# Will this change to a Trainium2 kernel pass its check?

The kernel runs 3 model parts in a row (tinystar, lstm, stablelm) on the 8 cores of one Trainium2 chip. It is written with Tile and Bass and kept as a source tree under src/, which a build step joins into one file. The check builds it, runs it in the instruction-level simulator with the race detector on, and compares the outputs with a reference. The source before the change passes.

## The change

~~~diff
--- a/src/duet.py
+++ b/src/duet.py
@@ -40,21 +40,21 @@
     def pieces(self):
         low, high = (0, 1), (2, 3)
         return (
-            (self.pump(2), self.second_drive, self.own_inputs(0), self.by_step(2), self.by_step(3), self.drive(1, low)),
-            (self.pump(2), self.own_inputs(1), self.drive(1, high), self.turn(5)),
-            (self.pump(2), self.project(0), self.first_rows, self.by_step(4), self.by_step(5), self.drive(2, low)),
-            (self.pump(2), self.own_inputs(2), self.drive(2, high), self.statistics, self.turn(5)),
-            (self.pump(2), self.by_step(6), self.by_step(7), self.drive(3, low), self.turned),
-            (self.pump(2), self.own_inputs(3), self.drive(3, high), self.qkv(0), self.turn(3)),
-            (self.pump(2), self.project(1), self.qkv(1)),
-            (self.pump(2), self.project(2), self.qkv(2), self.rotate),
+            (self.pump(2), self.second_drive, self.own_inputs(0), self.turn(3)),
+            (self.pump(2), self.by_step(2), self.by_step(3), self.own_inputs(1), self.drive(1, low), self.drive(1, high), self.turn(1)),
+            (self.pump(2), self.by_step(4), self.project(0), self.first_rows, self.turn(4)),
+            (self.pump(2), self.by_step(5), self.own_inputs(2), self.drive(2, low), self.drive(2, high), self.statistics, self.turn(1)),
+            (self.pump(2), self.turned, self.by_step(6), self.qkv(0), self.turn(1)),
+            (self.pump(2), self.by_step(7), self.own_inputs(3), self.drive(3, low), self.drive(3, high), self.turn(1)),
+            (self.pump(2), self.project(1), self.qkv(1), self.turn(1)),
+            (self.pump(2), self.project(2), self.qkv(2), self.rotate, self.turn(1)),
         )
     def sends(self):
         ls, sl, gather = self.ls, self.sl, self.exchange.gather
         inputs = lambda n: lambda: start.send_inputs(ls, self.exchange, n)
         rows = lambda i: lambda: self.outputs.rows(self.exchange, ls, i)
         tokens = lambda: self.outputs.tokens(self.exchange, ls)
-        return ((inputs(4),), (inputs(5),), (lambda: gather(sl.x[:], ls.first[:]), inputs(6)), (inputs(7),), (rows(0),), (), (rows(1),),
+        return ((inputs(2), inputs(3)), (inputs(4),), (lambda: gather(sl.x[:], ls.first[:]), inputs(5)), (inputs(6),), (inputs(7), rows(0)), (), (rows(1),),
                 (rows(2), tokens))
     def run(self, x, outputs):
         self.outputs = outputs
--- a/src/lstm/config.py
+++ b/src/lstm/config.py
@@ -5,5 +5,5 @@
 GATES = (0, 1, 3, 2)
 IN, FORGET, OUT, CELL = range(4)
 PITCH = 256
-EARLY = 4
+EARLY = 2
 
--- a/src/lstm/start.py
+++ b/src/lstm/start.py
@@ -21,9 +21,9 @@
         s.done(s.dve, p.y0, arena.pairs[3])
         s.done(s.pe, p.y0, c.ident, arena.pairs[3])
     for n in range(EARLY):
-        send_inputs(p, exchange, n, hold=n == 1)
-def send_inputs(p, exchange, n, hold=False):
-    exchange.gather(p.xt[n][:], p.xsend[:, n].rearrange("p f b -> p (f b)"), hold=hold)
+        send_inputs(p, exchange, n)
+def send_inputs(p, exchange, n):
+    exchange.gather(p.xt[n][:], p.xsend[:, n].rearrange("p f b -> p (f b)"))
 def start_state(lanes, arena, c, p):
     nc = lanes.nc
     with Section(lanes, "start_state") as s:
~~~

## Review

The diff reorders pieces, moves the sends and lowers EARLY from 4 to 2 while dropping the hold argument. This look reads src/duet.py, the file of the first hunk: how are pump, turn, drive, own_inputs, by_step, turned and the sends driven, and in what order do they run?

~~~text
$ cat -n src/duet.py | sed -n '1,80p'
1	from src.common import norm
2	from src.common.order import Section
3	from src.common.types import Act
4	from src.lstm import cell, project, start, steps
5	from src.stablelm import attend, heads, load, output
6	class Duet:
7	    def __init__(self, lanes, arena, c, ls, sl, keys, stream, exchange):
8	        self.lanes, self.arena, self.c, self.ls, self.sl, self.stream, self.exchange = lanes, arena, c, ls, sl, stream, exchange
9	        self.keys = keys
10	        self.own = [lanes.dma(f"own{i}") for i in range(5)]
11	    def turn(self, n):
12	        return lambda s: self.keys.turn(s, n)
13	    def pump(self, n):
14	        return lambda s: self.stream.pump(s, n)
15	    def drive(self, i, quarters, step=(0, 1)):
16	        return lambda s: cell.drive(s, self.arena, self.c, self.ls, i, quarters, step)
17	    def second_drive(self, s):
18	        s.pe.wait(s.dve, s.dve.n)
19	        self.drive(0, range(4), (1,))(s)
20	    def by_step(self, n):
21	        return lambda s: s.give(("inputs", n // 2), s.dve, cell.by_step(s, s.dve, self.ls, n // 2, n % 2))
22	    def own_inputs(self, i):
23	        def piece(s):
24	            s.sp.wait(s.dve, s.dve.n)
25	            project.own_columns(s, self.c, self.ls, i, self.own[i])
26	        return piece
27	    def project(self, i):
28	        return lambda s: project.pair(s, self.arena, self.c, self.ls, i, 7)
29	    def first_rows(self, s):
30	        project.first_rows(s, self.arena, self.c, self.ls, 6)
31	    def statistics(self, s):
32	        heads.statistics(s, self.sl)
33	        load.own_input(s, self.c, self.sl, self.own[4])
34	    def turned(self, s):
35	        heads.turned(s, self.arena, self.c, self.sl)
36	    def qkv(self, part):
37	        return lambda s: heads.project(s, self.arena, self.c, self.sl, part)
38	    def rotate(self, s):
39	        heads.rotate(s, self.sl)
40	    def pieces(self):
41	        low, high = (0, 1), (2, 3)
42	        return (
43	            (self.pump(2), self.second_drive, self.own_inputs(0), self.by_step(2), self.by_step(3), self.drive(1, low)),
44	            (self.pump(2), self.own_inputs(1), self.drive(1, high), self.turn(5)),
45	            (self.pump(2), self.project(0), self.first_rows, self.by_step(4), self.by_step(5), self.drive(2, low)),
46	            (self.pump(2), self.own_inputs(2), self.drive(2, high), self.statistics, self.turn(5)),
47	            (self.pump(2), self.by_step(6), self.by_step(7), self.drive(3, low), self.turned),
48	            (self.pump(2), self.own_inputs(3), self.drive(3, high), self.qkv(0), self.turn(3)),
49	            (self.pump(2), self.project(1), self.qkv(1)),
50	            (self.pump(2), self.project(2), self.qkv(2), self.rotate),
51	        )
52	    def sends(self):
53	        ls, sl, gather = self.ls, self.sl, self.exchange.gather
54	        inputs = lambda n: lambda: start.send_inputs(ls, self.exchange, n)
55	        rows = lambda i: lambda: self.outputs.rows(self.exchange, ls, i)
56	        tokens = lambda: self.outputs.tokens(self.exchange, ls)
57	        return ((inputs(4),), (inputs(5),), (lambda: gather(sl.x[:], ls.first[:]), inputs(6)), (inputs(7),), (rows(0),), (), (rows(1),),
58	                (rows(2), tokens))
59	    def run(self, x, outputs):
60	        self.outputs = outputs
61	        lanes, arena, c, ls, sl = self.lanes, self.arena, self.c, self.ls, self.sl
62	        start.turned(lanes, arena, c, ls, x, self.exchange)
63	        with Section(lanes, "wait") as s:
64	            self.keys.turn(s, 4)
65	        start.start_state(lanes, arena, c, ls)
66	        for n, (pieces, sends) in enumerate(zip(self.pieces(), self.sends())):
67	            steps.run(lanes, arena, c, ls, n, self.exchange, self.turn(5), pieces, sends)
68	            if n == 3:
69	                norm.power(lanes, c, sl, self.exchange.cc.last_trigger)
70	        with Section(lanes, "queries") as s:
71	            s.act.mark(lanes.nc.scalar.activation(c.spark[:], c.minus_half[:], Act.Exp))
72	            s.done(s.act, c.spark, c.minus_half)
73	            self.stream.pump(s, len(self.stream.loads) - self.stream.sent)
74	            heads.spread(s, self.arena, self.c, self.sl)
75	        self.decode()
76	        outputs.rows(self.exchange, ls, 3)
77	        outputs.store_tokens()
78	        for i in range(4):
79	            outputs.store_rows(i)
80	        for half in range(2):
~~~

src/duet.py shows the order: start.turned, a turn of 4, start_state, then eight steps.run rounds that each receive self.turn(5), pieces and sends. What remains open is how steps.run places them. This look searches the uses of gather, hold and the "inputs" order key named at line 21: where do they lie?

~~~text
$ grep -rnE 'gather|hold|"inputs"|EARLY|xsend|\bxt\b|steps\.run|\.give\(|\.take\(|def turn|def pump' src
src/duet.py:11:    def turn(self, n):
src/duet.py:13:    def pump(self, n):
src/duet.py:21:        return lambda s: s.give(("inputs", n // 2), s.dve, cell.by_step(s, s.dve, self.ls, n // 2, n % 2))
src/duet.py:34:    def turned(self, s):
src/duet.py:53:        ls, sl, gather = self.ls, self.sl, self.exchange.gather
src/duet.py:57:        return ((inputs(4),), (inputs(5),), (lambda: gather(sl.x[:], ls.first[:]), inputs(6)), (inputs(7),), (rows(0),), (), (rows(1),),
src/duet.py:67:            steps.run(lanes, arena, c, ls, n, self.exchange, self.turn(5), pieces, sends)
src/duet.py:81:            self.exchange.gather(sl.mixall[half][:].rearrange("p r u b -> p r (u b)"), sl.mixt[half][:].rearrange("p u b -> p (u b)"))
src/duet.py:85:            self.exchange.gather(sl.y2all[half][rows], sl.y2[rows])
src/duet.py:105:            d.take(0)
src/duet.py:106:            d.take(1)
src/duet.py:109:            d.take(2)
src/duet.py:110:            d.take(3)
src/outputs.py:12:        exchange.gather(self.y0[:, :, :], ls.y0[:])
src/outputs.py:14:        exchange.gather(self.y1[i][:, :, :], ls.y1[i][:].rearrange("b t u -> b (t u)"))
src/tinystar/layers.py:7:        exchange.gather(p.kvall[l][:], p.kv[:])
src/tinystar/start.py:28:    gap = arena.region("act", skip=36 * 1024).take("gap", [P, 2 * P], F32)
src/tinystar/project.py:47:            s.give(2 + n, lane)
src/tinystar/project.py:62:        queries(s, arena, p, l, p.slots.take(), tiles)
src/tinystar/plan.py:7:        self.x = [act.take(f"ts_x{h}", [P, D // 2], F32) for h in range(2)]
src/tinystar/plan.py:8:        self.kvall = [act.take("ts_kvall0", [P, 8, P], BF16)]
src/tinystar/plan.py:9:        self.wkv = [act.take("ts_wkv0", [P, KT, P], BF16)]
src/tinystar/plan.py:11:        self.kvall.append(act.take("ts_kvall1", [P, 8, P], BF16))
src/tinystar/plan.py:12:        self.wkv.append(act.take("ts_wkv1", [P, KT, P], BF16))
src/tinystar/plan.py:13:        self.xn = act.take("ts_xn", [P, D], BF16)
src/tinystar/plan.py:14:        self.ht = act.take("ts_ht", [P, KT, P], BF16)
src/tinystar/plan.py:15:        self.qt = act.take("ts_qt", [P, GROUPS, 512], BF16)
src/tinystar/plan.py:16:        self.kt = act.take("ts_kt", [P, JT, P], BF16)
src/tinystar/plan.py:17:        self.kv = act.take("ts_kv", [P, P], BF16)
src/tinystar/plan.py:18:        self.vrow = act.take("ts_vrow", [P, JT, P], BF16)
src/tinystar/plan.py:19:        self.vt = act.take("ts_vt", [P, JT, E], BF16)
src/tinystar/plan.py:20:        self.st = act.take("ts_st", [P, 2, 6], F32)
src/tinystar/plan.py:21:        self.mv = act.take("ts_mv", [P, 2], F32)
src/tinystar/plan.py:22:        self.rstd = act.take("ts_rstd", [P, 1], F32)
src/tinystar/plan.py:23:        self.top = act.take("ts_top", [P, 12], BF16)
src/tinystar/plan.py:24:        self.pt = [act.take(f"ts_pt{i}", [P, 512], BF16) for i in range(4)]
src/tinystar/plan.py:25:        self.ones = act.take("ts_ones", [P, E], BF16)
src/tinystar/plan.py:26:        self.inv = act.take("ts_inv", [P, 4], F32)
src/tinystar/plan.py:27:        self.diag = act.take("ts_diag", [P, 4, P], BF16)
src/tinystar/plan.py:28:        self.wide = act.take("ts_wide", [E, 512], F32)
(151 lines in all)
~~~

The list was cut at 40 of 151 lines, so it showed duet.py line 21 giving an "inputs" key but not the remaining uses; steps.run's definition was not shown. This look reads src/lstm/steps.py, imported at duet.py line 4: how are pieces, turn and sends placed within a round?

~~~text
$ cat -n src/lstm/steps.py | sed -n '1,70p'
1	from src.common.order import Section
2	from src.lstm import cell
3	def run(lanes, arena, c, p, n, exchange, wait, pieces, after):
4	    i, t = divmod(n, 2)
5	    with Section(lanes, f"step{n}") as s:
6	        if n == 0:
7	            state = p.h0t
8	            first, ready = cell.back(s, arena, p, 0, 0, state)
9	            wait(s)
10	            ready, _ = (cell.by_step(s, s.dve, p, 0, k) for k in range(2))
11	            s.pe.wait(s.dve, ready)
12	            cell.drive(s, arena, c, p, 0, range(4), (0,))
13	            first = ready = s.pe.n
14	            s.done(s.pe, state)
15	        else:
16	            state = p.state[(n - 1) // 2]
17	            first, ready = cell.back(s, arena, p, i, t, state[:, (n - 1) % 2])
18	            s.hand(s.pe, state)
19	        cell.advance(s, arena, p, i, t, ready)
20	        s.sp.wait(s.pe, first)
21	        for piece in pieces:
22	            piece(s)
23	    exchange.gather(p.state[i][:, t], p.send[t][:])
24	    for piece in after:
25	        piece()
~~~

steps.py showed each round as one Section of cell.back, cell.advance and the pieces in order; after the Section closes come a gather of p.send into p.state at line 23 and the sends. Those lines do not show the waits inside cell.back, cell.advance and the pieces. This look opens src/lstm/cell.py, called at lines 8 to 19: how do by_step, drive, back and advance wait, and in which PSUM bytes does drive write?

~~~text
$ cat -n src/lstm/cell.py | sed -n '1,80p'
1	from src.common import moves
2	from src.common.types import P, Act, Alu
3	from src.lstm.config import CELL, FORGET, FT, IN, KT, OUT, PITCH, SEQS
4	def gates_of(arena, i):
5	    return arena.bank(2 * (i % 2), 2)
6	def fold(s, p):
7	    both = p.w_in[:, 0:2, :]
8	    s.dve.mark(s.lanes.nc.vector.tensor_tensor(both, both, p.w_in[:, FT:KT, :], Alu.add))
9	    s.done(s.dve, p.w_in)
10	def by_step(s, lane, p, i, t):
11	    src = p.xt[2 * i + t]
12	    view = src[:].rearrange("p r (f b) -> p f b r", f=FT)
13	    n = moves.copy(s, lane, p.xs[i][:, t].rearrange("p f (b r) -> p f b r", r=8), view)
14	    s.done(lane, p.xs[i], src)
15	    return n
16	def drive(s, arena, c, p, i, quarters, steps=(0, 1)):
17	    nc, gates = s.lanes.nc, gates_of(arena, i)
18	    s.claim(s.pe, ("inputs", i), ("gates", i % 2))
19	    for q in quarters:
20	        out = gates[:, q * PITCH + steps[0] * SEQS:q * PITCH + (steps[-1] + 1) * SEQS]
21	        for k in range(FT):
22	            nc.tensor.matmul(out, lhsT=p.w_in[:, k, q * P:(q + 1) * P], rhs=p.xs[i][:, steps[0]:steps[-1] + 1, k, :], start=i > 0 and q % 2 == 0 and k == 0, stop=False,
23	                             skip_group_check=True)
24	        last = nc.tensor.matmul(out, lhsT=p.b_in[:, q * P:(q + 1) * P], rhs=c.ones[:, 0:len(steps) * SEQS], start=False, stop=False,
25	                                skip_group_check=True)
26	    s.pe.mark(last)
27	    s.done(s.pe, p.w_in, p.b_in, p.xs[i], c.ones, arena.pairs[i % 2])
28	def back(s, arena, p, i, t, state):
29	    nc, gates = s.lanes.nc, gates_of(arena, i)
30	    for q in (IN, FORGET, OUT, CELL):
31	        at = q * PITCH + t * SEQS
32	        for k in range(KT):
33	            last = nc.tensor.matmul(gates[:, at:at + SEQS], lhsT=p.w_back[:, k, q * P:(q + 1) * P], rhs=state[:, k, :], start=i + t == 0 and q % 2 == 0 and k == 0,
34	                                    stop=k == KT - 1, skip_group_check=True)
35	            if q == IN and k == 0:
36	                first = s.pe.mark(last)
37	    s.done(s.pe, p.w_back, arena.pairs[i % 2])
38	    return first, s.pe.mark(last)
39	def advance(s, arena, p, i, t, ready):
40	    nc, gates = s.lanes.nc, gates_of(arena, i)
41	    view = gates.rearrange("p (q n) -> p q n", n=PITCH)[:, :, t * SEQS:(t + 1) * SEQS]
42	    old, new = p.cell[t], p.cell[1 - t]
43	    s.act.wait(s.pe, ready)
44	    sig = s.act.mark(nc.scalar.activation(p.gate[:, 0:3, :], view[:, 0:3, :], Act.Sigmoid))
45	    tan = s.act.mark(nc.scalar.activation(p.gate[:, CELL, :], view[:, CELL, :], Act.Tanh))
46	    s.give(("gates", i % 2), s.act, tan)
47	    s.hand(s.act, arena.pairs[i % 2])
48	    s.dve.wait(s.act, sig)
49	    s.dve.mark(nc.vector.tensor_tensor(p.prod[:, 1, :], p.gate[:, FORGET, :], old[:], Alu.mult))
50	    s.dve.wait(s.act, tan)
51	    s.dve.mark(nc.vector.tensor_tensor(p.prod[:, 0, :], p.gate[:, IN, :], p.gate[:, CELL, :], Alu.mult))
52	    s.dve.wait_self()
53	    n = s.dve.mark(nc.vector.tensor_tensor(new[:], p.prod[:, 0, :], p.prod[:, 1, :], Alu.add))
54	    s.act.wait(s.dve, n)
55	    n = s.act.mark(nc.scalar.activation(p.prod[:, 0, :], new[:], Act.Tanh))
56	    s.dve.wait(s.act, n)
57	    s.hand(s.act, p.gate, p.prod, new)
58	    s.dve.mark(nc.vector.tensor_tensor(p.send[t][:], p.gate[:, OUT, :], p.prod[:, 0, :], Alu.mult))
59	    s.hand(s.dve, p.send[t])
60	    s.hand(s.dve, p.gate, p.prod, *p.cell, skip=1)
~~~

The round layout from src/lstm/steps.py uses Section from src/common/order.py, imported at its line 1, together with s.hand and s.done; cell.py line 46 uses s.give. This look reads that file: what does a Section wait on for tiles that it uses, and how are give and done keyed?

~~~text
$ cat -n src/common/order.py | sed -n '1,80p'
1	class Lane:
2	    def __init__(self, engine, sem):
3	        self.engine, self.sem, self.n, self.seen = engine, sem, 0, {}
4	    def mark(self, inst, by=1):
5	        inst.then_inc(self.sem, by)
6	        self.n += by
7	        return self.n
8	    def wait(self, other, n):
9	        if n > self.seen.get(other, 0):
10	            self.engine.wait_ge(other.sem, n)
11	            self.seen[other] = n
12	    def wait_self(self):
13	        self.wait(self, self.n)
14	class Lanes:
15	    def __init__(self, tc):
16	        nc = tc.nc
17	        self.tc, self.nc = tc, nc
18	        self.pe = Lane(nc.tensor, tc.alloc_semaphore("lane_pe"))
19	        self.act = Lane(nc.scalar, tc.alloc_semaphore("lane_act"))
20	        self.dve = Lane(nc.vector, tc.alloc_semaphore("lane_dve"))
21	        self.pool = Lane(nc.gpsimd, tc.alloc_semaphore("lane_pool"))
22	        self.sp = Lane(nc.sync, None)
23	        self.dmas = []
24	    def dma(self, name):
25	        lane = Lane(None, self.tc.alloc_semaphore(name))
26	        self.dmas.append(lane)
27	        return lane
28	class Section:
29	    def __init__(self, lanes, name):
30	        self.lanes, self.name, self.keys, self.credits, self.arrivals = lanes, name, {}, {}, {}
31	        self.ends, self.hands = {}, []
32	        self.pe, self.act, self.dve, self.pool, self.sp = lanes.pe, lanes.act, lanes.dve, lanes.pool, lanes.sp
33	    def _all(self):
34	        return [self.pe, self.act, self.dve, self.pool, self.sp, *self.lanes.dmas]
35	    def __enter__(self):
36	        for lane in self._all():
37	            lane.n, lane.seen = 0, {}
38	        self.guard = self.lanes.tc.tile_critical(name=self.name, done=self.keys)
39	        self.guard.__enter__()
40	        return self
41	    def done(self, lane, *tensors):
42	        self.ends.setdefault(lane, {}).update((t.name, t) for t in tensors)
43	    def hand(self, lane, *tensors, skip=0):
44	        self.hands.append((lane, lane.n + skip, tensors))
45	    def give(self, what, lane, n=None):
46	        self.credits.setdefault(what, []).append((lane, lane.n if n is None else n))
47	    def claim(self, lane, *what):
48	        for one in what:
49	            for other, n in self.credits.pop(one, ()):
50	                lane.wait(other, n)
51	    def arrived(self, lane, tensor):
52	        for dma, n in self.arrivals.get(tensor.name, ()):
53	            lane.wait(dma, n)
54	    def load(self, lane, out, in_, *tensors, engine=None, run=None):
55	        cap = {"max_dma_last_dim": run} if run else {}
56	        n = lane.mark((engine or self.lanes.nc.sync).dma_start(out=out, in_=in_, **cap), 16)
57	        if tensors:
58	            self.done(lane, *tensors)
59	        return n
60	    def __exit__(self, *args):
61	        if args[0] is None:
62	            for lane, n, tensors in self.hands:
63	                self.keys.setdefault((lane.sem, min(n, lane.n)), []).extend(t[:] for t in tensors)
64	            for lane in self._all():
65	                if lane.n:
66	                    self.keys.setdefault((lane.sem, lane.n), []).extend(t[:] for t in self.ends.get(lane, {}).values())
67	        return self.guard.__exit__(*args)
~~~

cell.py lines 16 to 38 put drive i and back on pair i%2, and order.py lines 43 to 50 show credits local to one Section. Hazards: turned and qkv(0) now share step4; inputs(2) to inputs(7) are each sent one round later; hold is gone; keys.turn counts move; pairs and banks may collide. This look opens src/stablelm/heads.py, called at duet.py lines 32 to 39: which waits lie between turned and project?

~~~text
$ cat -n src/stablelm/heads.py | sed -n '1,70p'
1	from src.common import moves, norm
2	from src.common.types import P, Alu, Axis
3	from src.stablelm.config import BATCH, E, EPS, GROUPS, HEADS, KT, OWN, PER, ROT
4	def halves(p):
5	    x = p.x[:].rearrange("b r n -> b (r n)")
6	    return [x[:, h * 512:(h + 1) * 512] for h in range(2)]
7	def statistics(s, p):
8	    norm.stats(s, halves(p), p, EPS)
9	    s.done(s.dve, p.x)
10	def turned(s, arena, c, p):
11	    ready = [norm.centre(s, p.xn[:, h * 512:(h + 1) * 512], x, p) for h, x in enumerate(halves(p))]
12	    s.done(s.dve, p.mv, p.rstd, p.xn, p.x)
13	    for h, lane in enumerate((s.dve, s.act)):
14	        ps = arena.bank16(6 + h)
15	        n = norm.turn(s, c, 6 + h, ps, [p.xn[:, k * P:(k + 1) * P] for k in range(4 * h, 4 * h + 4)], ready[h])
16	        lane.wait(s.pe, n)
17	        for k in (*range(4 * h, 4 * h + 4), *range(8 + 4 * h, 12 + 4 * h)):
18	            i = k % 4
19	            norm.scale(s, lane, p.ht[:, k, :], ps[:, i * P:(i + 1) * P], p.vec[:, k:k + 1], p.vec[:, KT + k:KT + k + 1])
20	        s.give(6 + h, lane)
21	        s.done(lane, p.ht, p.vec, arena.pairs[3])
22	    s.done(s.pe, p.xn, c.ident, arena.pairs[3])
23	def project(s, arena, c, p, n):
24	    nc = s.lanes.nc
25	    bank, cols = 6 + n % 2, slice(n * OWN, (n + 1) * OWN)
26	    s.claim(s.pe, bank)
27	    ps = arena.bank(bank)[:, 0:OWN]
28	    for k in range(KT):
29	        nc.tensor.matmul(ps, lhsT=p.ht[:, k, :], rhs=p.w[n][:, k, :], start=k == 0, stop=False)
30	    k = s.pe.mark(nc.tensor.matmul(ps, lhsT=c.ones[:, 0:P], rhs=p.bias[:, cols], start=False, stop=True))
31	    s.give(p.w[n].name, s.pe, k)
32	    lane = s.dve if n % 2 else s.act
33	    s.give(bank, lane, moves.copy_after(s, lane, p.qkv[:, cols], ps, (s.pe, k)))
34	    s.done(s.pe, p.ht, p.w[n], p.bias, c.ones, arena.pairs[3])
35	    s.done(lane, p.qkv, arena.pairs[3])
36	def rotate(s, p):
37	    nc = s.lanes.nc
38	    x = p.qkv[:, 0:2 * OWN].rearrange("p (h t r) -> p h t r", h=2 * HEADS, r=ROT)[:, :, 0:2, :]
39	    a, b = (p.rot[:, i, :].rearrange("p (h t r) -> p h t r", t=2, r=ROT) for i in range(2))
40	    s.dve.mark(nc.vector.tensor_tensor(a, x, p.cs[:, 0:2, :].unsqueeze(1).to_broadcast([P, 2 * HEADS, 2, ROT]), Alu.mult))
41	    for t in range(2):
42	        one = p.cs[:, 2 + t:3 + t, :].to_broadcast([P, 2 * HEADS, ROT])
43	        s.dve.mark(nc.vector.tensor_tensor(b[:, :, t, :], x[:, :, 1 - t, :], one, Alu.mult))
44	    s.dve.wait_self()
45	    n = s.dve.mark(nc.vector.tensor_tensor(x, a, b, Alu.add))
46	    s.dve.wait_self()
47	    q, k = p.qkv[:, 0:OWN], p.qkv[:, OWN:2 * OWN]
48	    s.dve.mark(nc.vector.tensor_tensor(k, q, k, Alu.mult))
49	    s.dve.wait_self()
50	    s.dve.mark(nc.vector.tensor_reduce(p.stat[:, 7, :], k.rearrange("p (h e) -> p h e", e=E), axis=Axis.X, op=Alu.add))
51	    s.act.wait(s.dve, n)
52	    for t in range(2):
53	        moves.copy(s, s.act, p.qd[:, :, t * E:(t + 1) * E], q.rearrange("p (h e) -> p h e", e=E))
54	    s.done(s.dve, p.qkv, p.rot, p.cs, p.stat)
55	    s.done(s.act, p.qkv, p.qd)
56	def regroup(s, p, ps, values, out, picks, rows=slice(0, P)):
57	    nc, n = s.lanes.nc, rows.stop - rows.start
58	    spread = p.conv[:, picks, 0:n].rearrange("p (c j) -> p c j", j=PER)
59	    cols = n // PER
60	    first = rows.start // PER
61	    wide = values[:, first:first + cols].unsqueeze(2).to_broadcast([P, cols, PER])
62	    k = s.dve.mark(nc.vector.tensor_tensor(spread, wide, p.place[:].unsqueeze(1).to_broadcast([P, cols, PER]), Alu.mult))
63	    s.pe.wait(s.dve, k)
64	    k = s.pe.mark(nc.tensor.matmul(ps[rows, 0:GROUPS], lhsT=p.conv[:, picks, 0:n], rhs=p.quarter[:], start=True, stop=True))
65	    k = moves.copy_after(s, s.dve, out[rows], ps[rows, 0:GROUPS], (s.pe, k))
66	    s.done(s.pe, p.conv, p.quarter)
67	    s.done(s.dve, p.conv, p.place, p.stat)
68	    return k
69	def spread(s, arena, c, p):
70	    nc = s.lanes.nc
~~~

In heads.py, turned gives credit 6 to DVE and 7 to ACT at line 20, ACT scaling half of ht, while project(0) claims only bank 6 at line 26. Whether PE waits for ACT elsewhere was not shown. This look opens src/common/norm.py, imported at heads.py line 1: do turn, scale or centre make PE wait for ACT, or order ACT before DVE?

~~~text
$ cat -n src/common/norm.py | sed -n '1,75p'
1	from contextlib import nullcontext
2	from src.common import moves
3	from src.common.types import Act, Alu
4	def stats(s, chunks, p, eps):
5	    for i, x in enumerate(chunks):
6	        s.dve.mark(s.lanes.nc.vector.bn_stats(p.st[:, i, :], x))
7	    finish_stats(s, p, eps)
8	def finish_stats(s, p, eps):
9	    nc = s.lanes.nc
10	    s.dve.wait_self()
11	    s.dve.mark(nc.vector.bn_aggr(p.mv[:], p.st[:]))
12	    s.dve.wait_self()
13	    s.dve.mark(nc.vector.tensor_scalar(p.rstd[:], p.mv[:, 1:2], eps, None, Alu.add))
14	    s.hand(s.dve, p.rstd)
15	    s.done(s.dve, p.st, p.mv)
16	def power(lanes, c, p, send=None):
17	    with lanes.tc.issue_after(send.ins) if send is not None else nullcontext():
18	        lanes.nc.gpsimd.tensor_tensor(p.rstd[:], p.rstd[:], c.minus_half[:], Alu.pow)
19	def centre(s, out, x, p):
20	    return s.dve.mark(s.lanes.nc.vector.tensor_scalar(out, x, p.mv[:, 0:1], p.rstd[:, 0:1], Alu.subtract, Alu.mult))
21	def turn(s, c, bank, ps, tiles, ready):
22	    s.claim(s.pe, bank)
23	    s.pe.wait(s.dve, ready)
24	    return moves.turn(s, c, ps, tiles)
25	def scale(s, lane, out, ps, gain, bias):
26	    nc = s.lanes.nc
27	    if lane is s.dve:
28	        return lane.mark(nc.vector.tensor_scalar(out, ps, gain, bias, Alu.mult, Alu.add))
29	    return lane.mark(nc.scalar.activation(out, ps, Act.Identity, bias=bias, scale=gain))
~~~

This look locates the code behind self.stream.pump, self.keys.turn and exchange.gather with its hold argument, all named in duet.py lines 12 to 14 and in the diff: in which files and lines do they lie, and where do xt or xsend placements stand?

~~~text
$ grep -rnE 'def (pump|turn|gather|copy|copy_after|own_columns|pair|first_rows)\(|hold|xsend|\.xt\b|self\.xs\b|Stream\(|Keys\(|\.ht = |\.w = .*sl_' src
src/duet.py:11:    def turn(self, n):
src/duet.py:13:    def pump(self, n):
src/duet.py:29:    def first_rows(self, s):
src/tinystar/plan.py:14:        self.ht = act.take("ts_ht", [P, KT, P], BF16)
src/tinystar/attend.py:61:    def turn(self, g, j):
src/schedule.py:38:    stream = Stream(lanes)
src/schedule.py:40:    keys = Keys(arena, c, sl)
src/schedule.py:41:    buffers = [*(t[:] for t in (*ts.kvall, *ls.xt, *ls.state, sl.x, *sl.mixall, *sl.y2all)), *outputs.buffers()]
src/common/norm.py:21:def turn(s, c, bank, ps, tiles, ready):
src/common/moves.py:2:def turn(s, c, out, tiles, rows=slice(0, P)):
src/common/moves.py:9:def copy(s, lane, out, in_):
src/common/moves.py:12:def copy_after(s, lane, out, in_, *counts):
src/common/stream.py:33:    def pump(self, s, n=1):
src/common/exchange.py:13:    def gather(self, every, mine, pattern="R p f -> S p R f", hold=False):
src/common/exchange.py:17:        self.cc.wait_inc(sem, inc, acquire=[every], block_collective=hold)
src/lstm/start.py:18:            moves.copy(s, lane, p.xsend[:].rearrange("p s f b -> p f s b")[:, 3 * h:3 * h + 3], src)
src/lstm/start.py:19:            s.done(lane, p.xsend)
src/lstm/start.py:24:        send_inputs(p, exchange, n, hold=n == 1)
src/lstm/start.py:25:def send_inputs(p, exchange, n, hold=False):
src/lstm/start.py:26:    exchange.gather(p.xt[n][:], p.xsend[:, n].rearrange("p f b -> p (f b)"), hold=hold)
src/lstm/project.py:5:def own_columns(s, c, p, i, lane):
src/lstm/project.py:8:def pair(s, arena, c, p, i, bank):
src/lstm/project.py:26:def first_rows(s, arena, c, p, bank):
src/lstm/cell.py:11:    src = p.xt[2 * i + t]
src/lstm/plan.py:6:        self.xt = [early.take(f"ls_xt{n}", [P, 8, FT * PER], BF16) for n in range(STEPS)]
src/lstm/plan.py:10:        self.xs = [act.take(f"ls_xs{i}", [P, 2, FT, SEQS], BF16) for i in range(4)]
src/lstm/plan.py:16:        self.xsend = act.take("ls_xsend", [P, STEPS, FT, PER], BF16)
src/stablelm/plan.py:16:        self.w = [arena.region("ring", skip=skip * KB).take(f"sl_w{n}", [P, KT, OWN], BF16) for n, skip in (("q", 0), ("k", 9), ("v", 54))]
src/stablelm/plan.py:42:        self.ht = arena.region("act", skip=26112).take("sl_ht", [P, KT, P], BF16)
src/stablelm/keys.py:9:    def turn(self, s, n, lanes=None):
~~~

norm.py gave turn a claim of the bank and a PE wait on DVE at lines 22 and 23. Grep placed sl_ht at act skip 26112 in src/stablelm/plan.py line 42, and ls_xs and ls_xsend in act too. This look reads src/lstm/plan.py: what offsets do xs and xsend get, since inputs(7) is now sent after turned?

~~~text
$ cat -n src/lstm/plan.py | sed -n '1,45p'
1	from src.common.types import BF16, F32, P
2	from src.lstm.config import FT, HID, KT, PER, SEQS, STEPS
3	class Plan:
4	    def __init__(self, arena):
5	        early = arena.region("act", skip=3072)
6	        self.xt = [early.take(f"ls_xt{n}", [P, 8, FT * PER], BF16) for n in range(STEPS)]
7	        act = arena.region("act", skip=12 * 1024)
8	        self.state = [act.take(f"ls_state{i}", [P, 2, KT, SEQS], BF16) for i in range(4)]
9	        self.h0t = act.take("ls_h0t", [P, KT, SEQS], BF16)
10	        self.xs = [act.take(f"ls_xs{i}", [P, 2, FT, SEQS], BF16) for i in range(4)]
11	        self.xown = act.take("ls_xown", [P, STEPS, SEQS], BF16)
12	        self.send = [act.take(f"ls_send{i}", [P, SEQS], BF16) for i in range(2)]
13	        self.cell = [act.take(f"ls_cell{i}", [P, SEQS], F32) for i in range(2)]
14	        self.gate = act.take("ls_gate", [P, 4, SEQS], F32)
15	        self.prod = act.take("ls_prod", [P, 2, SEQS], F32)
16	        self.xsend = act.take("ls_xsend", [P, STEPS, FT, PER], BF16)
17	        self.yt = act.take("ls_yt", [P, 2, SEQS], BF16)
18	        self.y1 = [act.take(f"ls_y1{i}", [SEQS, 2, P], BF16) for i in range(4)]
19	        self.y0 = arena.region("act", skip=46080).take("y0", [P, FT * P], BF16)
20	        const = arena.region("const", skip=11 * 1024)
21	        self.w_own = const.take("ls_w_own", [P, KT, P], BF16)
22	        self.b_in = const.take("ls_b_in", [1, 4 * P], BF16)
23	        self.b_own = const.take("ls_b_own", [P, 1], F32)
24	        raw = arena.region("raw")
25	        self.w_in = raw.take("ls_w_in", [P, KT, 4 * P], BF16)
26	        self.w_back = raw.take("ls_w_back", [P, KT, 4 * P], BF16)
27	        self.h0 = [arena.region("ring", skip=(8 + 9 * i) * 1024).take(f"ls_h0{i}", [SEQS, HID // 2], BF16) for i in range(2)]
28	        late = arena.region("ring", skip=62 * 1024)
29	        self.c0 = late.take("ls_c0", [SEQS, P], BF16)
30	        self.b_row = late.take("ls_b_row", [1, P], BF16)
31	        self.first = late.take("ls_first", [P, P], BF16)
~~~

The same grep pointed to src/stablelm/plan.py lines 16 and 42 for sl.w and sl_ht, the tile that heads.turned writes. This look reads that file: which act bytes does sl_ht take, what shapes and dtypes decide them, and which ring bytes hold sl_w?

~~~text
$ cat -n src/stablelm/plan.py | sed -n '1,60p'
1	from src.common.types import BF16, F32, P
2	from src.stablelm.config import BATCH, CHUNK, GROUPS, HALF, HEADS, KT, OWN, PER, ROT, RUN
3	KB = 1024
4	VALUES = (("ring", 18 * KB), ("ring", 27 * KB), ("ring", 36 * KB), ("ring", 45 * KB), ("raw", 0), ("ring", 0), ("ring", 54 * KB), ("raw", 8 * KB))
5	class Plan:
6	    def __init__(self, arena):
7	        const = arena.region("const", skip=14 * KB + 512)
8	        self.rows = const.take("sl_rows", [2 * KT, P], BF16)
9	        self.vec = const.take("sl_vec", [P, 2 * KT], F32)
10	        self.bias = const.take("sl_bias", [1, 3 * OWN], BF16)
11	        self.cs16 = const.take("sl_cs16", [P, 4, ROT], BF16)
12	        self.cs = const.take("sl_cs", [P, 4, ROT], F32)
13	        self.stack = const.take("sl_stack", [P, OWN // HEADS], BF16)
14	        self.place = const.take("sl_place", [P, PER], F32)
15	        self.quarter = const.take("sl_quarter", [P, GROUPS], F32)
16	        self.w = [arena.region("ring", skip=skip * KB).take(f"sl_w{n}", [P, KT, OWN], BF16) for n, skip in (("q", 0), ("k", 9), ("v", 54))]
17	        self.w_o = arena.region("ring", skip=9 * KB).take("sl_w_o", [P, KT, OWN], BF16)
18	        keys = arena.region("keys")
19	        self.keys = [keys.take(f"sl_k{i}", [P, CHUNK, RUN], BF16) for i in range(BATCH // CHUNK)]
20	        self.values = [arena.region(name, skip=skip).take(f"sl_v{i}", [P, CHUNK, RUN], BF16) for i, (name, skip) in enumerate(VALUES)]
21	        early = arena.region("act")
22	        self.x = early.take("sl_x", [P, 8, P], BF16)
23	        self.xown = early.take("sl_xown", [P, OWN], BF16)
24	        self.st = early.take("sl_st", [P, 2, 6], F32)
25	        self.mv = early.take("sl_mv", [P, 2], F32)
26	        self.rstd = early.take("sl_rstd", [P, 1], F32)
27	        self.stat = early.take("sl_stat", [P, 8, GROUPS], F32)
28	        early = arena.region("act", skip=3 * KB)
29	        self.qkv = early.take("sl_qkv", [P, 3 * OWN], F32)
30	        self.rot = early.take("sl_rot", [P, 2, 8 * 2 * ROT], F32)
31	        self.qd = early.take("sl_qd", [P, HEADS, P], BF16)
32	        self.qx = early.take("sl_qx", [P, 8, BATCH], BF16)
33	        self.y2all = [arena.region("act", skip=8 * KB).take(f"sl_y2all{i}", [P, 8, OWN], BF16) for i in range(2)]
34	        self.xn = arena.region("act", skip=43904).take("sl_xn", [P, HALF], BF16)
35	        late = arena.region("act", skip=12 * KB)
36	        self.quarters = late.take("sl_quarters", [P, GROUPS, P], F32)
37	        self.turned = late.take("sl_turned", [P, GROUPS, P], F32)
38	        self.back = late.take("sl_back", [P, GROUPS, P], BF16)
39	        self.weights = late.take("sl_weights", [P, GROUPS, P], BF16)
40	        self.px = [late.take(f"sl_px{g}", [P, 2, 8, PER], BF16) for g in range(GROUPS - 1)]
41	        self.px.append(arena.region("act", skip=43904).take("sl_px3", [P, 2, 8, PER], BF16))
42	        self.ht = arena.region("act", skip=26112).take("sl_ht", [P, KT, P], BF16)
43	        late = arena.region("act", skip=26112)
44	        self.m1 = late.take("sl_m1", [P, HEADS, P], BF16)
45	        self.mix32 = late.take("sl_mix32", [P, OWN], F32)
46	        self.mixb = late.take("sl_mixb", [P, OWN], BF16)
47	        self.mixt = [late.take(f"sl_mixt{i}", [P, 2, P // 2], BF16) for i in range(2)]
48	        self.y2 = late.take("sl_y2", [P, OWN], BF16)
49	        self.conv = late.take("sl_conv", [P, 2, P], F32)
50	        self.mixall = [late.take(f"sl_mixall{i}", [P, 8, 2, P // 2], BF16) for i in range(2)]
~~~

Grep pointed to src/common/stream.py line 33 for pump, which stands first in each piece tuple. qkv(0) moves from step5 to step4, so its weights may be loaded in the same Section. This look reads the file: which semaphore does a load use, does it wait for arrival, and does it make PE wait on ACT?

~~~text
$ cat -n src/common/stream.py | sed -n '1,60p'
1	RING = 10
2	class Load:
3	    def __init__(self, tensor, *copies, run=None):
4	        self.tensor, self.copies, self.names, self.run = tensor, copies, [tensor.name], run
5	    def over(self, *tensors):
6	        self.names += [t.name for t in tensors]
7	        return self
8	class Slots:
9	    def __init__(self, tensors):
10	        self.tensors, self.put, self.got = tensors, 0, 0
11	    def free(self, s, *tensors):
12	        s.hand(s.pe, *tensors)
13	        for t in tensors:
14	            s.give(t.name, s.pe)
15	    def load(self, view):
16	        self.put += 1
17	        t = self.tensors[(self.put - 1) % len(self.tensors)]
18	        return Load(t, (t[:], view), run=1536)
19	    def halves(self, low, high):
20	        load = self.load(low)
21	        half = load.tensor.shape[0] // 2
22	        return Load(load.tensor, (load.tensor[0:half], low), (load.tensor[half:], high), run=1536)
23	    def take(self):
24	        self.got += 1
25	        return self.tensors[(self.got - 1) % len(self.tensors)]
26	class Stream:
27	    def __init__(self, lanes):
28	        self.lanes = lanes
29	        self.rings = [lanes.dma(f"ring{i}") for i in range(RING)]
30	        self.loads, self.sent = [], 0
31	    def add(self, loads):
32	        self.loads += loads
33	    def pump(self, s, n=1):
34	        for load in self.loads[self.sent:self.sent + n]:
35	            lane = self.rings[self.sent % RING]
36	            s.sp.wait(lane, lane.n)
37	            s.claim(s.sp, *load.names)
38	            for out, in_ in load.copies:
39	                s.load(lane, out, in_, run=load.run)
40	            s.hand(lane, load.tensor)
41	            s.arrivals.setdefault(load.tensor.name, []).append((lane, lane.n))
42	            self.sent += 1
~~~

Grep pointed to src/stablelm/keys.py line 9 for turn, whose counts the diff moves. In the new step4 the turn(1) comes after qkv(0), and steps.py line 9 calls one inside step0. This look reads the file: does Keys.turn make PE wait on ACT between turned and qkv(0), and which banks and credits does it use?

~~~text
$ cat -n src/stablelm/keys.py | sed -n '1,50p'
1	from src.common import moves
2	from src.common.types import P
3	from src.stablelm.config import CHUNK
4	BLOCK = 4
5	class Keys:
6	    def __init__(self, arena, c, p):
7	        self.arena, self.c, self.p = arena, c, p
8	        self.next, self.section, self.copied = 0, None, {}
9	    def turn(self, s, n, lanes=None):
10	        if self.section is not s:
11	            self.section, self.copied = s, {}
12	        lanes = lanes or (s.dve, s.act)
13	        for q in range(self.next, self.next + n):
14	            at, ps = q * BLOCK % CHUNK, self.arena.bank16(4 + q % 2)
15	            tensor = self.p.keys[q * BLOCK // CHUNK]
16	            block = tensor[:, at:at + BLOCK, :].rearrange("p b n -> p (b n)")
17	            lane = lanes[q % len(lanes)]
18	            s.arrived(s.pe, tensor)
19	            s.claim(s.pe, 4 + q % 2)
20	            if q - 2 in self.copied:
21	                s.pe.wait(*self.copied[q - 2])
22	            k = moves.turn(s, self.c, ps, [block[:, i * P:(i + 1) * P] for i in range(8)])
23	            self.copied[q] = (lane, moves.copy_after(s, lane, block, ps, (s.pe, k)))
24	            s.give(4 + q % 2, *self.copied[q])
25	            s.give(("turned", tensor.name), *self.copied[q])
26	            s.done(s.pe, tensor, self.c.ident, self.arena.pairs[2])
27	            s.done(lane, tensor, self.arena.pairs[2])
28	        self.next += n
~~~

stream.py and keys.py showed pump waiting only on SP, and Keys.turn's own PE waits being for the key tile's loads, its bank's credits and the copy of block q-2 (keys.py 18-21), with turn(1) after qkv(0) in step4. No PE wait on ACT's ht scales stands between turned and qkv(0) on the lines read. Load order, moves.py bodies and exchange.py's hold stay unread. Question: does the check report ACT's ht write against PE's read?

## Verdict

1. The change moves qkv(0) into the step4 Section, where turned and by_step(6) already stood, moves inputs sends and keys turns, lowers EARLY to 2 and drops hold.
2. Before, turned ran in step4 and qkv(0) in step5 (duet.py 47-48). Section exit published ht under both DVE and ACT counts (heads.py 21, order.py 60-66), so a boundary stood between them.
3. Now order inside the Section comes from explicit waits. turned has DVE write ht tiles 0-3 and 8-11, ACT tiles 4-7 and 12-15 (heads.py 13-19). It gives bank 6 to DVE and 7 to ACT (line 20). project(0) claims bank 6 (25-26), so PE waits for DVE, then reads ht for each k. by_step(6) marks DVE; the keys turn comes later. ACT's writes and PE's reads are unordered: this should fire.
4. Gathers: by_step(4) to by_step(7) stand in steps 2, 3, 4 and 5, and each follows its send in the preceding round. Likely closed: steps.py 21-25 and the diff place each send before the Section that reads it, and exchange.py 17 in the grep passes acquire=[every].
5. Gates: drive 1, 2, 3 in steps 1, 3, 5 precede back in 2, 4, 6 and follow the pair's earlier round (cell.py 4-5). Closed for drive and back by PE's order, and for the earlier round by the pair handed on ACT's count (cell.py 47, order.py 60-66).
6. Open: whether sl_w for qkv(0) is loaded before step4, the keys' load order against moved turns, and hold in exchange.py. They weigh less than step 3. ACT likely finishes before PE reads, so the detector likely reports a race rather than a bad read.

Forecast: data race.

## The check

~~~text
tile_stack_tinystar_lstm_stablelm.py: 35 modules, 1531 lines
E   concourse.bass_interp.WorkerRaceCondition: Worker process crashed during simulation: 1 (exit code 1), 2 (exit code 1), 4 (exit code 1), 5 (exit code 1), 6 (exit code 1), 7 (exit code 1), 8 (exit code 1)
E   Worker 1 raised bass_rust.RaceCondition: Single-core race (core 0)
E   READ(timed_kernel/sl_ht_228) without proper synchronization with prior op WRITE(timed_kernel/sl_ht_228) which is Activation instruction #187, but this READ is only synchronized with Activation instructions through #186.
E   Prior Instruction I-2906 : ACT Activation wait:S[lane_pe]>=242 out=[dt.bfloat16@timed_kernel/sl_ht_228_set+512:[[2048, 128], [1, 128]]] in=[dt.bfloat16@banks67_set+1024:[[2048, 128], [1, 128]], dt.float32@timed_kernel/sl_vec_180_set+20:[[32, 128], [1, 1]], dt.float32@timed_kernel/sl_vec_180_set+4:[[32, 128], [1, 1]], 0] func=ActivationFunctionType.Identity  update:S[lane_act]++1 layer=timed_kernel
E   Current Instruction I-2920 :  PE Matmult out=[dt.float32@banks67_set:[[1024, 128], [1, 256]]] in=[dt.bfloat16@timed_kernel/sl_wq_187_set+1024:[[4096, 128], [1, 256]], dt.bfloat16@timed_kernel/sl_ht_228_set+512:[[2048, 128], [1, 128]]] start_tensor_calc=False stop_tensor_calc=False tile_size=(128, 128) tile_position=(0, 0)  layer=timed_kernel
E   Prior WRITE AP: PhysicalAccessPattern(ap=[[2048, 128], [1, 128]], offset=512, dtype=dt.bfloat16, dynamic_ap_info=None, memref='timed_kernel/sl_ht_228', memsetref='timed_kernel/sl_ht_228_set', shape_register=None, bass_ap=None)
E   Current READ AP: PhysicalAccessPattern(ap=[[2048, 128], [1, 128]], offset=512, dtype=dt.bfloat16, dynamic_ap_info=None, memref='timed_kernel/sl_ht_228', memsetref='timed_kernel/sl_ht_228_set', shape_register=None, bass_ap=None)
E   Shadow view of prior WRITE:1636
E   Shadow view of current READ:1636
E   Prior Instruction Traceback:
E     File "test_sim_stack_tinystar_lstm_stablelm.py", line 1161, in test_tile_stack_tinystar_lstm_stablelm
E       _rtest()
E     File "test_sim_stack_tinystar_lstm_stablelm.py", line 867, in test_tile_stack_tinystar_lstm_stablelm
E       _ret = tile_stack_tinystar_lstm_stablelm_kernel(tc, ins, outs)
E     File "src/main.py:9, in tile_stack_tinystar_lstm_stablelm_kernel
E       schedule__run(tc, ins, outs)
E     File "src/schedule.py:51, in schedule__run
E       duet__Duet(lanes, arena, c, ls, sl, keys, stream, exchange).run(ts.x, outputs)
E     File "src/duet.py:67, in run
E       lstm_steps__run(lanes, arena, c, ls, n, self.exchange, self.turn(5), pieces, sends)
E     File "src/lstm/steps.py:22, in lstm_steps__run
E       piece(s)
E     File "src/duet.py:35, in turned
E       stablelm_heads__turned(s, self.arena, self.c, self.sl)
E     File "src/stablelm/heads.py:19, in stablelm_heads__turned
E       common_norm__scale(s, lane, p.ht[:, k, :], ps[:, i * common_types__P:(i + 1) * common_types__P], p.vec[:, k:k + 1], p.vec[:, stablelm_config__KT + k:stablelm_config__KT + k + 1])
E     File "src/common/norm.py:29, in common_norm__scale
E       return lane.mark(nc.scalar.activation(out, ps, common_types__Act.Identity, bias=bias, scale=gain))
E   Current Instruction Traceback:
E     File "test_sim_stack_tinystar_lstm_stablelm.py", line 1161, in test_tile_stack_tinystar_lstm_stablelm
E       _rtest()
E     File "test_sim_stack_tinystar_lstm_stablelm.py", line 867, in test_tile_stack_tinystar_lstm_stablelm
E       _ret = tile_stack_tinystar_lstm_stablelm_kernel(tc, ins, outs)
E     File "src/main.py:9, in tile_stack_tinystar_lstm_stablelm_kernel
E       schedule__run(tc, ins, outs)
E     File "src/schedule.py:51, in schedule__run
E       duet__Duet(lanes, arena, c, ls, sl, keys, stream, exchange).run(ts.x, outputs)
E     File "src/duet.py:67, in run
E       lstm_steps__run(lanes, arena, c, ls, n, self.exchange, self.turn(5), pieces, sends)
E     File "src/lstm/steps.py:22, in lstm_steps__run
...
E     File "src/stablelm/heads.py:29, in stablelm_heads__project
E       nc.tensor.matmul(ps, lhsT=p.ht[:, k, :], rhs=p.w[n][:, k, :], start=k == 0, stop=False)
E   caused by RuntimeError: in instruction I-2920: OpDebugInfo(OpDebugInfoData { op_name: None, tensorizer_id: None, filename: Some("tile_stack_tinystar_lstm_stablelm.py"), lineno: Some(469), bass_funcname: Some("stablelm_heads__project"), kernel_name: Some("test_tile_stack_tinystar_lstm_stablelm:timed_kernel"), 
E   (The other workers' errors are in this exception's `raised`, and on stderr.)
1 failed
~~~

## Finding the cause

The run reported PE's matmul at heads.py line 29 reading sl_ht at offset 512 while synchronized only through ACT #186, the ACT scale #187 being its writer. A patch would add a credit in turned and a claim in project. This look lists give and claim lines in src/stablelm: which keys are used?

~~~text
$ grep -rnE '\.give\(|\.claim\(' src/stablelm
src/stablelm/attend.py:18:            s.claim(s.pe, ("turned", keys.name))
src/stablelm/attend.py:76:        s.claim(s.pe, 4 + g)
src/stablelm/heads.py:20:        s.give(6 + h, lane)
src/stablelm/heads.py:26:    s.claim(s.pe, bank)
src/stablelm/heads.py:31:    s.give(p.w[n].name, s.pe, k)
src/stablelm/heads.py:33:    s.give(bank, lane, moves.copy_after(s, lane, p.qkv[:, cols], ps, (s.pe, k)))
src/stablelm/heads.py:74:        s.claim(s.pe, 6 + u)
src/stablelm/heads.py:82:        s.give(6 + u, lane)
src/stablelm/heads.py:84:    s.claim(s.pe, 6)
src/stablelm/heads.py:86:    s.give(6, s.dve, regroup(s, p, arena.bank(6), p.stat[:, 7, :], p.stat[:, 0, :], 0))
src/stablelm/keys.py:19:            s.claim(s.pe, 4 + q % 2)
src/stablelm/keys.py:24:            s.give(4 + q % 2, *self.copied[q])
src/stablelm/keys.py:25:            s.give(("turned", tensor.name), *self.copied[q])
~~~

The run did not settle two hazards left open: the load order for sl_w and the keys, and hold. Grep earlier put Stream and Keys in src/schedule.py lines 38 to 41. This look reads that file: which loads come first in the stream?

~~~text
$ cat -n src/schedule.py | sed -n '1,60p'
1	from src.common.arena import Arena
2	from src.common.consts import Consts
3	from src.common.exchange import Exchange
4	from src.common.order import Lanes, Section
5	from src.common.stream import Stream
6	from src.duet import Duet
7	from src.outputs import Outputs
8	from src.lstm import load as lstm_load
9	from src.lstm.config import STEPS
10	from src.lstm.plan import Plan as LstmPlan
11	from src.stablelm import load as stablelm_load
12	from src.stablelm.keys import Keys
13	from src.stablelm.plan import Plan as StablelmPlan
14	from src.tinystar import layers as tinystar
15	from src.tinystar import load as tinystar_load
16	from src.tinystar.plan import Plan as TinystarPlan
17	SENDS = 2 + STEPS + STEPS + 1 + 1 + STEPS // 2 + 2 + 2
18	def all_loads(ins, c, ts, ls, sl):
19	    first, second = tinystar_load.loads(ins, ts, 0), tinystar_load.loads(ins, ts, 1)
20	    halves = stablelm_load.cache(sl.keys, ins["stablelm_k_past"], 2)
21	    keys = [halves[i:i + 2] for i in range(0, len(halves), 2)]
22	    values = stablelm_load.cache(sl.values, ins["stablelm_v_past"], 2)
23	    w_q, w_k, w_v, w_o = stablelm_load.weights(ins, sl)
24	    slots = ts.slots.tensors
25	    for load in values[12:14]:
26	        load.over(sl.w[2])
27	    w_back, w_in, h0a, h0b, c0, *rest = lstm_load.loads(ins, c, ls)
28	    start = [c0.over(slots[6]), *rest, w_v.over(slots[6]), h0a.over(slots[0]), w_q.over(slots[0]), h0b.over(slots[1]), w_k.over(slots[1])]
29	    wkv, w_q1, w_o1 = second[:3]
30	    return [*first, wkv, *keys[0], w_q1, w_o1, *keys[1], *second[3:9], w_back, w_in, *keys[2], *keys[3], *second[9:], *keys[4], *start,
31	            *(half for pair in keys[5:] for half in pair), *values, w_o]
32	def run(tc, ins, outs):
33	    nc = tc.nc
34	    arena, lanes = Arena(nc), Lanes(tc)
35	    ts, ls, sl = TinystarPlan(arena), LstmPlan(arena), StablelmPlan(arena)
36	    c = Consts(lanes, arena)
37	    outputs = Outputs(nc, outs, c.pid)
38	    stream = Stream(lanes)
39	    stream.add(all_loads(ins, c, ts, ls, sl))
40	    keys = Keys(arena, c, sl)
41	    buffers = [*(t[:] for t in (*ts.kvall, *ls.xt, *ls.state, sl.x, *sl.mixall, *sl.y2all)), *outputs.buffers()]
42	    vectors = lanes.dma("sl_vectors")
43	    with Exchange(tc, SENDS, buffers) as exchange:
44	        def between():
45	            with Section(lanes, "sl_small") as s:
46	                stablelm_load.small(s, ins, sl, vectors)
47	        def before_last():
48	            with Section(lanes, "sl_columns") as s:
49	                stablelm_load.columns(s, arena, c, sl, 4)
50	        tinystar.run(lanes, arena, c, ts, stream, exchange, ins, between, before_last, keys)
51	        Duet(lanes, arena, c, ls, sl, keys, stream, exchange).run(ts.x, outputs)
52	    for half in range(2):
53	        outputs.store_last(sl.y2all[half], half)
~~~

The hold argument dropped by the diff was found by grep at src/common/exchange.py lines 13 and 17, where it feeds block_collective. This look reads the file: what does a gather do with hold?

~~~text
$ cat -n src/common/exchange.py | sed -n '1,40p'
1	from src.common.types import GROUPS
2	class Exchange:
3	    def __init__(self, tc, sems, buffers):
4	        self.tc, self.used = tc, 0
5	        self.open = tc.collective(replica_groups=GROUPS, shared_outs=buffers, sems=sems)
6	    def __enter__(self):
7	        self.cc = self.open.__enter__()
8	        return self
9	    def __exit__(self, *args):
10	        if args[0] is None:
11	            assert self.used == len(self.cc.sems), f"{self.used} sends"
12	        return self.open.__exit__(*args)
13	    def gather(self, every, mine, pattern="R p f -> S p R f", hold=False):
14	        sem = self.cc.sems[self.used]
15	        self.used += 1
16	        inc = self.cc.remote_dma_broadcast_einops(every, mine, remote_sem=sem, repeat=pattern)
17	        self.cc.wait_inc(sem, inc, acquire=[every], block_collective=hold)
~~~

schedule.py lines 28 to 31 put w_q, w_v and w_k in start, ahead of keys[5:] and values, so qkv(0)'s weights precede those loads. exchange.py line 17 passes hold to block_collective. This look finds block_collective in lib/concourse: where does it lie, since the change drops the one hold that EARLY=4 used?

~~~text
$ grep -rnE block_collective lib/concourse
(library or docs, not printed)
~~~

Grep of src/stablelm showed heads.py lines 20 and 26, with keys 6+h and bank the ones used. This look reads src/lstm/start.py whole, the file of the third hunk: how do the EARLY sends, xsend writers and start_state stand after the change?

~~~text
$ cat -n src/lstm/start.py | sed -n '1,60p'
1	from src.common import moves
2	from src.common.order import Section
3	from src.common.types import P
4	from src.lstm import cell
5	from src.lstm.config import EARLY, FIRST_I, FT, KT, PER, SEQS
6	def turned(lanes, arena, c, p, x, exchange):
7	    half = FT // 2 * P
8	    with Section(lanes, "handover") as s:
9	        ready = [moves.copy(s, s.act, p.y0[:, 0:half], x[0][:]), moves.copy(s, s.dve, p.y0[:, half:], x[1][:])]
10	        s.done(s.act, x[0])
11	        s.done(s.dve, x[1])
12	        for h, lane in enumerate((s.act, s.dve)):
13	            s.pe.wait(lane, ready[h])
14	            n = moves.turn(s, c, arena.bank16(6 + h), [p.y0[:, (3 * h + f) * P:(3 * h + f + 1) * P] for f in range(FT // 2)])
15	            lane.wait(s.pe, n)
16	        for h, lane in enumerate((s.act, s.dve)):
17	            src = arena.bank16(6 + h)[:, 0:half].rearrange("p (f i) -> p f i", i=P)[:, :, FIRST_I:].rearrange("p f (s b) -> p f s b", b=PER)
18	            moves.copy(s, lane, p.xsend[:].rearrange("p s f b -> p f s b")[:, 3 * h:3 * h + 3], src)
19	            s.done(lane, p.xsend)
20	        s.done(s.act, p.y0, arena.pairs[3])
21	        s.done(s.dve, p.y0, arena.pairs[3])
22	        s.done(s.pe, p.y0, c.ident, arena.pairs[3])
23	    for n in range(EARLY):
24	        send_inputs(p, exchange, n)
25	def send_inputs(p, exchange, n):
26	    exchange.gather(p.xt[n][:], p.xsend[:, n].rearrange("p f b -> p (f b)"))
27	def start_state(lanes, arena, c, p):
28	    nc = lanes.nc
29	    with Section(lanes, "start_state") as s:
30	        ps = arena.bank16(4)
31	        n = moves.turn(s, c, ps, [p.h0[k // 4][:, k % 4 * P:(k % 4 + 1) * P] for k in range(KT)], slice(0, SEQS))
32	        moves.copy_after(s, s.dve, p.h0t[:].rearrange("p k b -> p (k b)"), ps[:, 0:KT * SEQS], (s.pe, n))
33	        ps = arena.bank16(5)
34	        nc.tensor.transpose(ps[:, 0:SEQS], p.c0[:], c.ident[0:SEQS, 0:SEQS])
35	        n = s.pe.mark(nc.tensor.transpose(ps[:, SEQS:SEQS + 1], p.b_row[:], c.ident[0:1, 0:1]))
36	        moves.copy_after(s, s.act, p.cell[0][:], ps[:, 0:SEQS], (s.pe, n))
37	        moves.copy(s, s.act, p.b_own[:], ps[:, SEQS:SEQS + 1])
38	        cell.fold(s, p)
39	        s.done(s.pe, *p.h0, p.c0, p.b_row, c.ident, arena.pairs[2])
40	        s.done(s.dve, p.h0t, arena.pairs[2])
41	        s.done(s.act, p.cell[0], p.b_own, arena.pairs[2])
~~~

start.py showed the two EARLY gathers now without a hold, ahead of start_state. Grep pointed to lib/concourse/tile.py lines 607 to 806 and open_sends.py line 656. This look reads tile.py 600 to 679: when does a collective need a wait that Pool executes?

~~~text
$ cat -n lib/concourse/tile.py | sed -n '600,679p'
(library or docs, not printed)
~~~

The same grep pointed to lib/concourse/tile.py lines 734 to 806, inside wait_inc. This look reads that stretch: what does a wait without block_collective order for the sends that follow it?

~~~text
$ cat -n lib/concourse/tile.py | sed -n '728,807p'
(library or docs, not printed)
~~~

Grep pointed to lib/concourse/open_sends.py line 656, a message naming wait_inc with block_collective as a remedy. This look reads around it: on what condition over open sends is it raised, and could dropping the hold reach that condition?

~~~text
$ cat -n lib/concourse/open_sends.py | sed -n '600,670p'
(library or docs, not printed)
~~~

tile.py and open_sends.py showed that a hold keeps later sends of the same collective behind a Pool wait, and that the refusal concerns local_sem slots, which exchange.py line 16 does not pass. The message names sl_ht, whose ACT credit goes to bank 7 while project(0) claims 6. Does a credit on ht claimed by project remove this race, and does anything else follow?

The message names ACT instruction #187 writing sl_ht at offset 512, which is tile 4, and PE matmul I-2920 of heads.py line 29 reading it while synchronized through ACT #186. In turned, DVE scales ht tiles 0-3 and 8-11, ACT tiles 4-7 and 12-15 (lines 13-19); line 20 credits bank 6 to DVE and bank 7 to ACT. project(0) claims bank 6 at line 26, so PE waits for DVE's scales, not for ACT's. Before, turned closed step4 and qkv(0) stood in step5, so the Section exit published ht under both counts. The changed step4 line, with self.turned, self.by_step(6), self.qkv(0) in one Section, removed that boundary.

~~~diff
--- a/src/stablelm/heads.py
+++ b/src/stablelm/heads.py
@@ -18,12 +18,13 @@
             i = k % 4
             norm.scale(s, lane, p.ht[:, k, :], ps[:, i * P:(i + 1) * P], p.vec[:, k:k + 1], p.vec[:, KT + k:KT + k + 1])
         s.give(6 + h, lane)
+        s.give("ht", lane)
         s.done(lane, p.ht, p.vec, arena.pairs[3])
     s.done(s.pe, p.xn, c.ident, arena.pairs[3])
 def project(s, arena, c, p, n):
     nc = s.lanes.nc
     bank, cols = 6 + n % 2, slice(n * OWN, (n + 1) * OWN)
-    s.claim(s.pe, bank)
+    s.claim(s.pe, bank, "ht")
     ps = arena.bank(bank)[:, 0:OWN]
     for k in range(KT):
         nc.tensor.matmul(ps, lhsT=p.ht[:, k, :], rhs=p.w[n][:, k, :], start=k == 0, stop=False)
~~~

PE now waits for the last ht scale of both DVE and ACT before the first matmul of qkv(0), so the reported race should be gone. The check likely passes; the remaining doubt is the dropped hold, whose ordering the step0 state gather likely supplies.

~~~text
tile_stack_tinystar_lstm_stablelm.py: 35 modules, 1532 lines
Relative error of output 0 in the simulator: 4.693e-03
Relative error of output 1 in the simulator: 4.977e-03
Relative error of output 2 in the simulator: 6.113e-03
1 passed
~~~

The fix was run again with one part left out at a time (lines of the changed kernel):
- src/stablelm/heads.py:21: needed; without it: E   concourse.bass_interp.WorkerRaceCondition: Worker process crashed during simulation: 1 (exit code 1), 2 (exit code 1), 3 (exit code 1), 4 (exit code 1), 5 (exit code 1), 6 (exit code 1), 7 (exit c
- src/stablelm/heads.py:26: needed; without it: E   concourse.bass_interp.WorkerRaceCondition: Worker process crashed during simulation: 1 (exit code 1), 2 (exit code 1), 3 (exit code 1), 4 (exit code 1), 5 (exit code 1), 6 (exit code 1), 7 (exit c

## Why

In src/stablelm/heads.py, turned has DVE scale sl_ht tiles 0-3 and 8-11 and ACT tiles 4-7 and 12-15, crediting bank 6 to DVE and bank 7 to ACT. The change moved qkv(0) from step5 into step4, the Section of turned; there project claimed bank 6 alone, so PE waited for DVE's scales, not ACT's. The changed kernel stopped with a RaceCondition: PE matmul I-2920 read sl_ht at offset 512, written by Activation instruction #187, while synchronized through #186. With a credit "ht" given by both lanes and claimed in project, the check passed; leaving out either line brought a WorkerRaceCondition back, its tile not printed. Here qkv(0)'s reads of sl_ht held in a Section after turned's, or in turned's own Section behind a claim covering both writers; there they failed behind bank 6's claim alone.

Read before the verdict: src/duet.py:1-80, src/lstm/steps.py:1-70, src/lstm/cell.py:1-80, src/common/order.py:1-80, src/stablelm/heads.py:1-70, src/common/norm.py:1-75, src/lstm/plan.py:1-45, src/stablelm/plan.py:1-60, src/common/stream.py:1-60, src/stablelm/keys.py:1-50.
